# Will this change to a Trainium2 kernel pass its check?

The kernel runs 3 model parts in a row (vith, minicpm2, bitnet) on the 8 cores of one Trainium2 chip. It is written with Tile and Bass and kept as a source tree under src/, which a build step joins into one file. The check builds it, runs it in the instruction-level simulator with the race detector on, and compares the outputs with a reference. The source before the change passes.

## The change

~~~diff
--- a/src/schedule.py
+++ b/src/schedule.py
@@ -30,15 +30,16 @@
     weave(k, "v_kv1", v_qkv.run(k, V1, "vk"), (stream.beside(4), 0, 1), (m_tables.turn(k, banks.TURNS), 0, 1), (b_tables.build(k), 1, 1))
     k.stage = "v_attn"
     mixed, ready = {}, {}
-    q1, oproj0 = v_qkv.run(k, V1, "q", ready, every=5, late=True), v_oproj.run(k, V0, (*banks.PRODUCTS, banks.SUM), mixed, late=True)
-    weave(k, "v_attn", v_attention.run(k, mixed, ready), (q1, 0, 1), (stream.beside(7), 0, 1), (warm(k, banks.SUM, 4, 1), 4, 1), (by(3, oproj0), 7, 1))
+    q1, oproj0 = v_qkv.run(k, V1, "q", ready, every=5, late=True), v_oproj.run(k, V0, (*banks.PRODUCTS, banks.SUM), mixed)
+    weave(k, "v_attn", v_attention.run(k, mixed, ready), (q1, 0, 1), (stream.beside(7), 0, 1), (warm(k, banks.SUM, 4, 1), 4, 1), (by(5, oproj0), 7, 1))
     v_oproj.share(k, V0)
     weave(k, "v_oproj1", v_oproj.run(k, V1, banks=banks.HIGH))
     v_oproj.share(k, V1)
-    weave(k, "v_norm0", v_norms.second(k, V0))
+    keys = [(lo, min(60, lo + 8), (0, 1, 3, 4)[i % 4], i % 2 == 0) for i, lo in enumerate(range(0, 60, 8))]
+    weave(k, "v_keys", b_cache.turns(k, keys[:6]))
+    weave(k, "v_norm0", v_norms.second(k, V0), (warm(k, 5, 3, 2), 0, 1))
     v_norms.share(k, V0)
-    keys = [(lo, min(60, lo + 8), (5, 6, 3, 4)[i % 4], i % 2 == 0) for i, lo in enumerate(range(0, 60, 8))]
-    weave(k, "v_norm1", b_cache.turns(k, keys), (v_norms.second(k, V1), 2, 1), (m_mlp.clear(k), 7, 1))
+    weave(k, "v_norm1", v_norms.second(k, V1), (b_cache.turns(k, keys[6:]), 1, 1), (warm(k, 5, 3, 2), 0, 1), (m_mlp.clear(k), 3, 1))
     v_norms.share(k, V1)
     k.stage = "v_mlp"
     weave(k, "v_up0", v_mlp.up(k, V0), (stream.beside(3), 1, 1))
~~~

## Review

The diff reorders b_cache.turns and v_norms.second and adds two warm calls in src/schedule.py, replaces banks 5 and 6 by 0 and 1, and drops late from v_oproj.run. What does the whole schedule around the hunk look like, and which modules do these names come from?

~~~text
$ cat -n src/schedule.py | sed -n '1,75p'
1	from src.bitnet import cache as b_cache, down as b_down, mix as b_mix, mlp as b_mlp, norms as b_norms, oproj as b_oproj, qkv as b_qkv, rope as b_rope, scores as b_scores, tables as b_tables
2	from src.common import banks, consts, vectors
3	from src.common.matmul import by, warm
4	from src.common.parts import A, B, C, V0, V1
5	from src.common.section import weave
6	from src.minicpm2 import attention as m_attention, mlp as m_mlp, norms as m_norms, oproj as m_oproj, output as m_output, qkv as m_qkv, tables as m_tables
7	from src.vith import attention as v_attention, embed, mlp as v_mlp, norms as v_norms, oproj as v_oproj, output as v_output, qkv as v_qkv
8	STAGES = ["start", "v_qkv", "v_attn", "v_mlp", "m_ab", "m_c", "b_attn", "b_oproj", "b_mlp", "tail", "end"]
9	def _start(k, stream):
10	    embed.load(k)
11	    embed.load_vectors(k)
12	    weave(k, "vectors_clear", vectors.clear(k))
13	    consts.build(k)
14	    stream.now(3)
15	    vectors.load(k)
16	    weave(k, "embed", embed.turn(k))
17	    for half in (V0, V1):
18	        weave(k, f"v_first{half.name}", v_norms.first(k, half), (warm(k, 4, 2, 2), 0, 1))
19	        v_norms.share(k, half)
20	    m_tables.load(k, k.nc.sync)
21	    b_tables.load(k, k.nc.sync)
22	    m_tables.build(k)
23	    weave(k, "warm_start", warm(k, 4, 1, 5))
24	    weave(k, "vectors", vectors.turn(k, 3))
25	    for half in (V0, V1):
26	        weave(k, f"v_bias{half.name}", v_norms.add_bias(k, half, "vith_b_o"))
27	def _vith(k, stream):
28	    k.stage = "v_qkv"
29	    weave(k, "v_qkv0", v_qkv.run(k, V0, "vqk"), (stream.beside(6), 0, 1))
30	    weave(k, "v_kv1", v_qkv.run(k, V1, "vk"), (stream.beside(4), 0, 1), (m_tables.turn(k, banks.TURNS), 0, 1), (b_tables.build(k), 1, 1))
31	    k.stage = "v_attn"
32	    mixed, ready = {}, {}
33	    q1, oproj0 = v_qkv.run(k, V1, "q", ready, every=5, late=True), v_oproj.run(k, V0, (*banks.PRODUCTS, banks.SUM), mixed, late=True)
34	    weave(k, "v_attn", v_attention.run(k, mixed, ready), (q1, 0, 1), (stream.beside(7), 0, 1), (warm(k, banks.SUM, 4, 1), 4, 1), (by(3, oproj0), 7, 1))
35	    v_oproj.share(k, V0)
36	    weave(k, "v_oproj1", v_oproj.run(k, V1, banks=banks.HIGH))
37	    v_oproj.share(k, V1)
38	    weave(k, "v_norm0", v_norms.second(k, V0))
39	    v_norms.share(k, V0)
40	    keys = [(lo, min(60, lo + 8), (5, 6, 3, 4)[i % 4], i % 2 == 0) for i, lo in enumerate(range(0, 60, 8))]
41	    weave(k, "v_norm1", b_cache.turns(k, keys), (v_norms.second(k, V1), 2, 1), (m_mlp.clear(k), 7, 1))
42	    v_norms.share(k, V1)
43	    k.stage = "v_mlp"
44	    weave(k, "v_up0", v_mlp.up(k, V0), (stream.beside(3), 1, 1))
45	    weave(k, "v_down0", v_mlp.down(k, V0), (stream.beside(4), 0, 1))
46	    v_oproj.share(k, V0)
47	    weave(k, "v_up1", v_mlp.up(k, V1, banks=banks.HIGH[:2]), (stream.beside(3), 2, 1))
48	    weave(k, "v_down1", v_mlp.down(k, V1, every=5), (_v0_to_m(k), 1, 1))
49	    m_norms.share(k, A)
50	    m_norms.share(k, B)
51	    v_oproj.share(k, V1)
52	def _v0_to_m(k):
53	    yield from v_output.finish(k, V0)
54	    for part in (A, B):
55	        yield from m_norms.first(k, part, k.dve.count)
56	def _v1_to_m(k):
57	    yield from v_output.finish(k, V1)
58	    yield from m_norms.first(k, C, k.dve.count)
59	def _minicpm2(k, stream):
60	    k.stage = "m_ab"
61	    weave(k, "m_qkva", warm(k, 3, 1, 8), (m_qkv.run(k, A), 0, 1), (m_norms.keep_input(k, A), 0, 1))
62	    weave(k, "m_attna", m_attention.run(k, A), (m_qkv.run(k, B), 0, 1), (stream.beside(8, 2), 0, 1), (v_output.turn(k, V0, (2, 2)), 0, 1))
63	    v_output.store(k, V0)
64	    weave(k, "m_oproja", m_oproj.run(k, A))
65	    m_oproj.share(k, A)
66	    weave(k, "m_firstc", _v1_to_m(k), (m_norms.keep_input(k, B), 3, 1))
67	    m_norms.share(k, C)
68	    weave(k, "m_attnb01", m_attention.run(k, B, (0, 1)), (m_norms.second(k, A), 4, 1), (m_norms.keep_input(k, C), 1, 1), (warm(k, 0, 6, 2), 0, 1), (stream.beside(4), 2, 1))
69	    m_norms.share(k, A)
70	    weave(k, "m_attnb2", m_attention.run(k, B, (2,)), (v_output.turn(k, V1, (2, 2)), 0, 1), (warm(k, 0, 4, 2), 0, 1))
71	    weave(k, "m_gatea", m_mlp.gate_up(k, A, every=12), (stream.beside(3), 0, 1))
72	    v_output.store(k, V1)
73	    weave(k, "m_downa", m_mlp.down(k, A))
74	    m_oproj.share(k, A)
75	    weave(k, "m_oprojb", m_oproj.run(k, B, banks=banks.HIGH))
~~~

Lines 1 to 7 of src/schedule.py map b_cache to src/bitnet/cache.py, warm to src/common/matmul.py and v_norms to src/vith/norms.py. What does b_cache.turns do with each tuple of keys, which bank does it write, and does it hold state that the order of the eight entries needs?

~~~text
$ cat -n src/bitnet/cache.py | sed -n '1,60p'
1	from src.common.section import wait
2	def turns(k, jobs):
3	    nc, free = k.nc, {}
4	    for lo, hi, bank, by_act in jobs:
5	        engine, copy, line = (nc.scalar, nc.scalar.copy, k.act) if by_act else (nc.vector, nc.vector.tensor_copy, k.dve)
6	        if bank in free:
7	            wait(nc.tensor, *free[bank])
8	        ps = k.bank16(bank, 128, (hi - lo) * 128)
9	        for c in range(hi - lo):
10	            tr = nc.tensor.transpose(ps[:, c * 128 : (c + 1) * 128], k.sb["b_kraw"][:, lo + c, :], k.sb["ident"][:])
11	        wait(engine, k.pe, k.pe.mark(tr))
12	        free[bank] = line, line.mark(copy(k.sb["b_kt"][:, lo:hi, :].rearrange("p c s -> p (c s)"), ps))
13	        k.finish(pe=[bank, "b_kraw", "ident"], **{"act" if by_act else "dve": [bank, "b_kt"]})
14	        yield
~~~

src/bitnet/cache.py line 3 creates free anew in each call, and lines 6 to 7 wait only for banks in it; the cut at keys[6:] therefore starts with an empty free. The result shows no other state. For the warm calls in the diff, which bank does warm write in src/common/matmul.py, how does it wait, and what does by do?

~~~text
$ cat -n src/common/matmul.py | sed -n '1,75p'
1	from src.common.section import wait
2	def pipeline(k, groups, banks, take, every=None, late=False, ahead={}):
3	    pe, free, filled, issued = k.nc.tensor, {}, [], 0
4	    def evacuate():
5	        while filled:
6	            g, ps, count = filled.pop(0)
7	            free[banks[g % len(banks)]] = take(g, ps, count)
8	    for g, (rows, cols, products) in enumerate(groups):
9	        if g in ahead:
10	            ahead[g]()
11	        bank = banks[g % len(banks)]
12	        if bank in free:
13	            wait(pe, *free[bank])
14	        ps = k.bank(bank, rows, cols * len(products))
15	        for i, steps in enumerate(products):
16	            for s, (lhsT, rhs) in enumerate(steps):
17	                mm = pe.matmul(ps[:, i * cols : (i + 1) * cols], lhsT=lhsT, rhs=rhs, start=s == 0, stop=s == len(steps) - 1)
18	                issued += 1
19	                if every and issued % every == 0 and (s < len(steps) - 1 or i < len(products) - 1):
20	                    yield
21	        filled.append((g, ps, k.pe.mark(mm)))
22	        if not late:
23	            evacuate()
24	        yield
25	        evacuate()
26	def by(steps, stage):
27	    for i, _ in enumerate(stage):
28	        if i % steps == steps - 1:
29	            yield
30	def warm(k, bank, steps, count):
31	    for step in range(steps):
32	        for _ in range(count):
33	            mm = k.nc.tensor.matmul(k.bank(bank, 128, 512), lhsT=k.sb["ident"][:], rhs=k.sb["filler"][:], start=True, stop=True)
34	        k.pe.mark(mm)
35	        if step == steps - 1:
36	            k.finish(pe=[bank, "ident", "filler"])
37	        yield
~~~

The schedule hands bank numbers to turns, and src/bitnet/cache.py line 8 obtains the tile through k.bank16 while line 13 calls k.finish. Where are bank16, finish, the bank constants and the users of b_kraw and b_kt over the whole of src/?

~~~text
$ grep -rnE 'def (bank16|bank|finish|mark|wait|weave|start|open|by|use|need)\b|b_kraw|b_kt\b|PRODUCTS|banks\.SUM|HIGH =|SUM =|TURNS' src
src/minicpm2/output.py:10:def finish(k, part, half=None):
src/minicpm2/output.py:13:    yield from residual.add(k, k.sb[f"m_x{n}"][:, t, :], rs, banks.SUM, scale=DAMP, copy16=k.sb[f"m_y{n}"][:, t, :], keep=False)
src/minicpm2/mlp.py:2:from src.common.banks import PRODUCTS
src/minicpm2/mlp.py:34:    yield from pipeline(k, groups, PRODUCTS, take, every)
src/minicpm2/mlp.py:35:    k.finish(pe=[*PRODUCTS, "m_wgate", "m_wup", f"m_hall{n}"], act=[*PRODUCTS, "m_gate"], dve=[*PRODUCTS, "m_gate", f"m_hid{n}"])
src/minicpm2/mlp.py:43:def down(k, part, every=None, banks=PRODUCTS, half=None):
src/minicpm2/norms.py:20:def second(k, part, bank=banks.SUM):
src/minicpm2/oproj.py:2:from src.common.banks import PRODUCTS
src/minicpm2/oproj.py:4:def run(k, part, banks=PRODUCTS):
src/schedule.py:30:    weave(k, "v_kv1", v_qkv.run(k, V1, "vk"), (stream.beside(4), 0, 1), (m_tables.turn(k, banks.TURNS), 0, 1), (b_tables.build(k), 1, 1))
src/schedule.py:33:    q1, oproj0 = v_qkv.run(k, V1, "q", ready, every=5, late=True), v_oproj.run(k, V0, (*banks.PRODUCTS, banks.SUM), mixed, late=True)
src/schedule.py:34:    weave(k, "v_attn", v_attention.run(k, mixed, ready), (q1, 0, 1), (stream.beside(7), 0, 1), (warm(k, banks.SUM, 4, 1), 4, 1), (by(3, oproj0), 7, 1))
src/schedule.py:127:        weave(k, f"m_rowsc{first}", m_output.turn(k, C, banks.TURNS, half=first))
src/common/norm.py:62:def scale(k, tag, out, tiles_of, squared, bias=None, bank=banks.SUM):
src/common/section.py:6:    def mark(self, inst):
src/common/section.py:10:def wait(engine, line, count):
src/common/section.py:33:def weave(k, name, main, *others):
src/common/banks.py:1:PRODUCTS = (0, 1)
src/common/banks.py:3:HIGH = (3, 4, 5, 6)
src/common/banks.py:4:SUM = 2
src/common/banks.py:7:TURNS = (6, 7)
src/common/attention.py:6:    return (*banks.SCORES[: len(units)], *banks.TURNS[: len(units)])
src/common/attention.py:40:        ps = k.bank16(banks.TURNS[u % 2], 128, len(unit.starts) * unit.rows)
src/common/attention.py:46:        src = k.bank16(banks.TURNS[u % 2], 128, len(unit.starts) * unit.rows).rearrange("p (c n) -> p c n", n=unit.rows)
src/common/attention.py:53:        pending.append((u % 2, mixes[u](banks.TURNS[u % 2])))
src/common/matmul.py:26:def by(steps, stage):
src/common/kernel.py:9:    def bank(self, i, rows, cols, row0=0, col0=0):
src/common/kernel.py:11:    def bank16(self, i, rows, cols, row0=0, col0=0):
src/common/kernel.py:14:    def finish(self, **used):
src/vith/output.py:6:def finish(k, part):
src/vith/output.py:8:    yield from residual.add(k, k.sb[f"v_x{n}"][:], k.sb[f"v_rs{n}"][:], banks.SUM, copy16=k.sb[f"v_y{n}"][:], keep=False)
src/vith/mlp.py:2:from src.common.banks import PRODUCTS
src/vith/mlp.py:8:def up(k, part, lo=0, hi=HID_TILES, banks=PRODUCTS):
src/vith/mlp.py:27:        HID_TILES, PRODUCTS, ["v_wdown", f"v_hid{n}"], every,
src/vith/qkv.py:1:from src.common.banks import PRODUCTS, SUM
src/vith/qkv.py:37:    yield from pipeline(k, groups, PRODUCTS, take, every, late, ahead)
src/vith/qkv.py:40:        pe=[*PRODUCTS, f"v_hall{part.name}", *[FROM[w][0] for w in what], *([SUM, "v_vt", "ident"] if with_v else [])],
src/vith/qkv.py:41:        **({"act": ["vec", *PRODUCTS, *(["v_vt"] if with_v else []), *(["v_k"] if with_k else [])]} if with_v or with_k else {}),
src/vith/qkv.py:42:        **({"dve": [*PRODUCTS, *(["v_q", "vec"] if with_q else []), *([SUM, "v_v"] if with_v else [])]} if with_v or with_q else {}),
src/vith/norms.py:20:    x_at, x16_at = yield from residual.add(k, x, sb[f"v_rs{n}"][:], banks.SUM, copy16=x16)
(50 lines in all)
~~~

Lines 30 to 37 of src/common/matmul.py show that warm writes 512 columns, marks each group and finishes only at its last step; lines 26 to 29 show that by yields once per steps yields of its stage. bank16 and finish are at src/common/kernel.py lines 11 and 14. The list was cut, so users of b_kraw stay open. What does all of src/common/kernel.py hold, and does finish make the next stage wait?

~~~text
$ grep -rnE '.*' src/common/kernel.py
1:from src.common.hw import BF16
2:from src.common.section import Lines
3:class Kernel:
4:    def __init__(self, tc, ins, outs, arena):
5:        self.tc, self.nc, self.ins, self.outs = tc, tc.nc, ins, outs
6:        self.sb, self.banks = arena, arena.banks
7:        self.lines = Lines(tc)
8:        self.dram = {}
9:    def bank(self, i, rows, cols, row0=0, col0=0):
10:        return self.banks[i][row0 : row0 + rows, col0 : col0 + cols]
11:    def bank16(self, i, rows, cols, row0=0, col0=0):
12:        view = self.banks[i][row0 : row0 + rows, :].bitcast(BF16)
13:        return view[:, col0 : col0 + cols]
14:    def finish(self, **used):
15:        for name, things in used.items():
16:            line = getattr(self, name)
17:            assert line.count, name
18:            listed = self.done.setdefault((line.sem, line.count), [])
19:            listed.extend((self.banks[t] if isinstance(t, int) else self.sb[t])[:] for t in things)
20:    def named(self, *aps):
21:        return [self.sb.name_of[ap.tensor.name] for ap in aps]
~~~

src/common/kernel.py lines 14 to 19 only append banks and tensors to k.done under a line's semaphore and count; they wait for nothing. What does all of src/common/section.py do with done, is weave a critical section, and how does it order one stage after another?

~~~text
$ grep -rnE '.*' src/common/section.py
1:from contextlib import contextmanager
2:SETS = 3
3:class Line:
4:    def __init__(self, tc, name):
5:        self.sem, self.count = tc.alloc_semaphore(name), 0
6:    def mark(self, inst):
7:        inst.then_inc(self.sem, 1)
8:        self.count += 1
9:        return self.count
10:def wait(engine, line, count):
11:    if count:
12:        engine.wait_ge(line.sem, count)
13:class Lines:
14:    def __init__(self, tc):
15:        self.sets = [{n: Line(tc, f"{n}{i}") for n in ("pe", "act", "dve", "pool")} for i in range(SETS)]
16:        self.turn = 0
17:    def next(self):
18:        self.turn += 1
19:        lines = self.sets[self.turn % SETS]
20:        for line in lines.values():
21:            line.count = 0
22:        return lines
23:@contextmanager
24:def section(k, name):
25:    lines = k.lines.next()
26:    k.pe, k.act, k.dve, k.pool = (lines[n] for n in ("pe", "act", "dve", "pool"))
27:    k.done = {}
28:    with k.tc.tile_critical(name=name, done=k.done):
29:        yield
30:        for line in lines.values():
31:            if line.count:
32:                k.done.setdefault((line.sem, line.count), [])
33:def weave(k, name, main, *others):
34:    with section(k, name):
35:        for i, _ in enumerate(main):
36:            for stage, first, every in others:
37:                if i >= first and (i - first) % every == 0:
38:                    next(stage, None)
39:        for stage, _, _ in others:
40:            for _ in stage:
(41 lines in all)
~~~

src/common/section.py lines 24 to 41 give each weave fresh counts, a rotating line set out of three and a tile_critical; leftovers are drained at its end. Hazards named: oproj0 now advances five yields for each turn (by) and evacuates at once, so mixed or banks 0, 1, 2 may be taken too early; banks 0, 1, 3, 4, 5 across sections; k.pe counts mixed with warm. How does src/vith/oproj.py use mixed and its banks?

~~~text
$ cat -n src/vith/oproj.py | sed -n '1,60p'
1	from src.common import exchange, partial
2	from src.common.banks import PRODUCTS
3	from src.common.section import wait
4	from src.vith.config import HEADS, TILES
5	def run(k, part, banks=PRODUCTS, mixed=None, late=False):
6	    sb, n = k.sb, part.name
7	    if mixed is not None:
8	        wait(k.nc.tensor, k.act, mixed[n])
9	    yield from partial.project(
10	        k, part, sb[f"v_part{n}"][:], range(TILES),
11	        lambda s, m: sb["v_wo"][:, s, m * 128 : (m + 1) * 128], lambda s: sb[f"v_mix{n}"][:, s, :],
12	        HEADS, banks, ["v_wo", f"v_mix{n}"], late=late,
13	    )
14	def share(k, part):
15	    exchange.swap(k, k.sb[f"v_rs{part.name}"][:], k.sb[f"v_part{part.name}"][:])
~~~

src/vith/oproj.py line 8 waits on the tensor engine for mixed[n] before any product, through partial.project. The generator starts at main step 7 in both versions, so mixed must be set by then; by(5) only speeds what follows. What does all of src/vith/attention.py yield and store in mixed and ready, and does it use banks 0, 1 or 2?

~~~text
$ grep -rnE '.*' src/vith/attention.py
1:from src.common import attention
2:from src.common.hw import TOKENS
3:from src.common.parts import HALVES, V1
4:from src.common.section import wait
5:from src.vith.config import DIM, HEADS
6:def _score(k, part, j, at, ready):
7:    def go(ps):
8:        if part is V1:
9:            wait(k.nc.tensor, k.dve, ready["q", j])
10:        return k.nc.tensor.matmul(ps, lhsT=k.sb["v_q"][:, j, at : at + 128], rhs=k.sb["v_k"][:, j, :], start=True, stop=True)
11:    return go
12:def _mix(k, part, j, mixed):
13:    sb, pe, n = k.sb, k.nc.tensor, part.name
14:    def go(bank):
15:        ps = k.bank(bank, DIM, part.count)
16:        for c in range(4):
17:            mm = pe.matmul(ps, lhsT=sb["v_v"][:, c, j * DIM : (j + 1) * DIM], rhs=sb[f"v_pt{n}"][:, j, c, :], start=c == 0, stop=c == 3)
18:        done = k.pe.mark(mm)
19:        def take():
20:            wait(k.nc.scalar, k.pe, done)
21:            mixed[n] = k.act.mark(k.nc.scalar.copy(sb[f"v_mix{n}"][:, j, :], ps))
22:            return k.act, mixed[n]
23:        return take
24:    return go
25:def run(k, mixed, ready):
26:    units, mixes = [], {}
27:    for part in HALVES:
28:        for j in range(HEADS):
29:            for i in range(2):
30:                store = k.sb[f"v_pt{part.name}"][:, j, :, i * 128 : (i + 1) * 128]
31:                units.append(attention.Unit(128, TOKENS, _score(k, part, j, part.first + i * 128, ready), range(0, TOKENS, 128), store))
32:            mixes[len(units) - 1] = _mix(k, part, j, mixed)
33:    yield from attention.run(k, units, k.sb["v_p"], k.sb["v_stat"], mixes, by_act=lambda u: u % 2 == 0)
34:    used, names = attention.used_banks(units), ["v_pt0", "v_pt1", "v_p", "v_stat"]
35:    k.finish(pe=[*used, *names, "v_q", "v_k", "v_v", "ident"], act=[*used, *names, "v_mix0", "v_mix1"], dve=[*used, *names])
36:    yield
~~~

src/vith/attention.py line 21 keeps mixed[n] as an act count, and the first oproj0 product stays at main step 7 in both versions; those lines do not show banks 0 to 2 in attention. The moved keys sections also depend on memory. Where are b_kraw, b_kt and filler placed, loaded, released or used over the whole of src/?

~~~text
$ grep -rnE 'b_kraw|b_kt\b|"filler"|m_y. *=|"v_x[01]?"|slot\(|release|m_mlp.clear|def clear|def second' src
src/minicpm2/mlp.py:38:def clear(k):
src/minicpm2/norms.py:20:def second(k, part, bank=banks.SUM):
src/schedule.py:41:    weave(k, "v_norm1", b_cache.turns(k, keys), (v_norms.second(k, V1), 2, 1), (m_mlp.clear(k), 7, 1))
src/common/consts.py:10:    ("filler", (128, 512), BF16, "start", "end"),
src/common/consts.py:20:    g.memset(sb["filler"][:], 0.0)
src/common/vectors.py:25:def clear(k):
src/common/matmul.py:33:            mm = k.nc.tensor.matmul(k.bank(bank, 128, 512), lhsT=k.sb["ident"][:], rhs=k.sb["filler"][:], start=True, stop=True)
src/common/matmul.py:36:            k.finish(pe=[bank, "ident", "filler"])
src/vith/embed.py:35:    k.finish(act=[1, "v_x0", "v_x1"])
src/vith/norms.py:17:def second(k, part):
src/bitnet/plan.py:10:    ("b_kraw", (128, PAIRS, DIM), BF16, "v_qkv", "v_mlp"),
src/bitnet/plan.py:11:    ("b_kt", (128, PAIRS, PAST), BF16, "v_attn", "b_attn"),
src/bitnet/plan.py:56:KEYS = [Load("b_kraw", _pairs("bitnet_k_past"), "v_qkv", cut=6)]
src/bitnet/cache.py:10:            tr = nc.tensor.transpose(ps[:, c * 128 : (c + 1) * 128], k.sb["b_kraw"][:, lo + c, :], k.sb["ident"][:])
src/bitnet/cache.py:12:        free[bank] = line, line.mark(copy(k.sb["b_kt"][:, lo:hi, :].rearrange("p c s -> p (c s)"), ps))
src/bitnet/cache.py:13:        k.finish(pe=[bank, "b_kraw", "ident"], **{"act" if by_act else "dve": [bank, "b_kt"]})
src/bitnet/scores.py:18:            mm = k.nc.tensor.matmul(self.st[:, c : c + 4], lhsT=k.sb["b_kt"][:, pair, :], rhs=q[:, b, h, :], start=True, stop=True)
src/bitnet/scores.py:66:        pe=[*banks, "b_kt", "b_q", "b_prod", "one32", "b_st", "ident32", "ident", "b_p"],
src/bitnet/norms.py:23:def second(k):
~~~

src/bitnet/plan.py lines 10 and 11 keep b_kraw from v_qkv to v_mlp and b_kt from v_attn to b_attn, so placement holds both before and after the move; src/schedule.py has no stream call between lines 34 and 41. What does src/vith/norms.py second yield, which banks does it use, and does it take counts that warm or turns on the pe, act or dve line could alter?

~~~text
$ grep -rnE '.*' src/vith/norms.py
1:from src.common import banks, exchange, norm, residual
2:from src.common.hw import ALU
3:from src.common.vectors import column
4:from src.vith.config import TILES
5:def share(k, part):
6:    exchange.gather(k, k.sb[f"v_hall{part.name}"][:], k.sb[f"v_h{part.name}"][:].rearrange("p t n -> p (t n)"))
7:def first(k, part):
8:    x, tag = k.sb["v_xperm"][:, :, part.slots], f"v{part.name}"
9:    squared = yield from norm.center(k, tag, x, x, k.sb["v_ga"][:])
10:    yield from norm.scale(k, tag, k.sb[f"v_h{part.name}"][:], range(TILES), squared, bias=k.sb["v_ba"][:])
11:def add_bias(k, part, name):
12:    x = k.sb[f"v_x{part.name}"]
13:    bias = norm.along(k.sb["vec"][:, column(name)], part.width)
14:    k.dve.mark(k.nc.vector.tensor_tensor(x[:], x[:], bias, op=ALU.add))
15:    k.finish(dve=[f"v_x{part.name}", "vec"])
16:    yield
17:def second(k, part):
18:    n, sb, tag = part.name, k.sb, f"v{part.name}"
19:    x, x16 = sb[f"v_x{n}"][:], sb[f"v_x16{n}"][:]
20:    x_at, x16_at = yield from residual.add(k, x, sb[f"v_rs{n}"][:], banks.SUM, copy16=x16)
21:    squared = yield from norm.center(k, tag, x, x16, sb["vec"][:, column("vith_g_m")], x_at, x16_at)
22:    yield from norm.scale(k, tag, sb[f"v_h{n}"][:], range(TILES), squared, bias=sb["vec"][:, column("vith_b_m")])
23:    yield from add_bias(k, part, "vith_b_down")
~~~

src/vith/norms.py line 20 passes banks.SUM to residual.add and line 22 leaves norm.scale its default, which the earlier list at src/common/norm.py line 62 gave as banks.SUM. x_at and x16_at are handed to norm.center. Which banks does src/common/norm.py use in center and scale, and are its waits taken from mark results, or from running counts that another generator can change?

~~~text
$ cat -n src/common/norm.py | sed -n '1,80p'
1	from src.common import banks
2	from src.common.hw import ALU, BF16, F32, FN
3	from src.common.section import wait
4	WIDE = 12 * 32
5	_LIVES = (("v0", "start", "v_mlp"), ("v1", "start", "v_mlp"), ("ma", "v_mlp", "m_ab"), ("mb", "v_mlp", "b_attn"), ("mc", "m_ab", "b_mlp"), ("b", "m_c", "end"))
6	ENTRIES = [
7	    (f"nm_{kind}_{name}", (128, size), dtype, first, last)
8	    for name, first, last in _LIVES
9	    for kind, size, dtype in (("sq", WIDE, BF16), ("xg", WIDE, F32), ("row", 64, F32))
10	]
11	def spread(ap, tiles):
12	    return ap.unsqueeze(1).broadcast_to([ap.shape[0], tiles, ap.shape[1]])
13	def along(ap, n):
14	    return ap.unsqueeze(2).broadcast_to([ap.shape[0], ap.shape[1], n])
15	def flat(buffer, tiles, n):
16	    return buffer[:, 0 : tiles * n].rearrange("p (t n) -> p t n", n=n)
17	def column_sums(k, ps, src, tiles):
18	    for i, t in enumerate(tiles):
19	        mm = k.nc.tensor.matmul(ps, lhsT=k.sb["ones"][:], rhs=src[:, t, :], start=i == 0, stop=i == len(tiles) - 1)
20	    return k.pe.mark(mm)
21	def rstd(k, row, ps, width, after):
22	    act = k.nc.scalar
23	    wait(act, k.pe, after)
24	    v = k.act.mark(act.activation(row, ps, FN.Ln, bias=k.sb["eps"][:], scale=1.0 / width))
25	    wait(act, k.act, v)
26	    return k.act.mark(act.activation(row, row, FN.Exp, scale=-0.5))
27	def center(k, tag, x, x16, gain, x_at=0, x16_at=0):
28	    nc, tiles, n = k.nc, x.shape[1], x.shape[2]
29	    sq, xg = (flat(k.sb[f"nm_{kind}_{tag}"], tiles, n) for kind in ("sq", "xg"))
30	    mean = k.bank(banks.LN_STAT, 128, n)
31	    wait(nc.tensor, k.dve, x16_at)
32	    v = column_sums(k, mean, x16, range(tiles))
33	    wait(nc.vector, k.dve, x_at)
34	    wait(nc.vector, k.pe, v)
35	    v = k.dve.mark(nc.vector.scalar_tensor_tensor(xg, spread(mean, tiles), -1.0 / (128 * tiles), x, op0=ALU.mult, op1=ALU.add))
36	    wait(nc.scalar, k.dve, v)
37	    v = k.act.mark(nc.scalar.activation(sq, xg, FN.Square))
38	    wait(nc.vector, k.act, v)
39	    k.dve.mark(nc.vector.tensor_tensor(xg, xg, along(gain, n), op=ALU.mult))
40	    k.finish(pe=[banks.LN_STAT, "ones", *k.named(x16)], dve=[banks.LN_STAT, f"nm_xg_{tag}", *k.named(x, gain)], act=[f"nm_sq_{tag}", f"nm_xg_{tag}"])
41	    yield
42	    return v
43	def runs(tiles_of):
44	    out, first = [], 0
45	    for i in range(1, len(tiles_of) + 1):
46	        if i == len(tiles_of) or tiles_of[i] != tiles_of[i - 1] + 1:
47	            out.append((first, i, tiles_of[first]))
48	            first = i
49	    return out
50	def squares(k, tag, x, gain, tiles_of, x_at=0):
51	    nc, n = k.nc, x.shape[2]
52	    sq = flat(k.sb[f"nm_sq_{tag}"], x.shape[1], n)
53	    xg = flat(k.sb[f"nm_xg_{tag}"], len(tiles_of), n)
54	    wait(nc.scalar, k.dve, x_at)
55	    wait(nc.vector, k.dve, x_at)
56	    squared = k.act.mark(nc.scalar.activation(sq, x, FN.Square))
57	    for first, last, at in runs(tiles_of):
58	        v = k.dve.mark(nc.vector.tensor_tensor(xg[:, first:last, :], x[:, at : at + last - first, :], along(gain[:, first:last], n), op=ALU.mult))
59	    k.finish(act=[f"nm_sq_{tag}", *k.named(x)], dve=[f"nm_xg_{tag}", *k.named(x, gain)])
60	    yield
61	    return squared
62	def scale(k, tag, out, tiles_of, squared, bias=None, bank=banks.SUM):
63	    nc, n, tiles = k.nc, out.shape[2], out.shape[1]
64	    have = max(tiles_of) + 1
65	    sq, xg = flat(k.sb[f"nm_sq_{tag}"], have, n), flat(k.sb[f"nm_xg_{tag}"], tiles, n)
66	    bank = bank if bias is None else banks.LN_STAT
67	    row, ps = k.sb[f"nm_row_{tag}"][:, 0:n], k.bank(bank, 128, n, col0=256)
68	    wait(nc.tensor, k.act, squared)
69	    v = column_sums(k, ps, sq, tiles_of)
70	    v = rstd(k, row, ps, 128 * len(tiles_of), v)
71	    wait(nc.vector, k.act, v)
72	    wait(nc.vector, k.dve, k.dve.count)
73	    if bias is None:
74	        k.dve.mark(nc.vector.tensor_tensor(out, xg, spread(row, tiles), op=ALU.mult))
75	    else:
76	        v = k.dve.mark(nc.vector.tensor_tensor(xg, xg, spread(row, tiles), op=ALU.mult))
77	        wait(nc.vector, k.dve, v)
78	        k.dve.mark(nc.vector.tensor_tensor(out, xg, along(bias, n), op=ALU.add))
79	    k.finish(pe=[bank, "ones", f"nm_sq_{tag}"], act=[bank, "eps", f"nm_row_{tag}"], dve=[f"nm_row_{tag}", f"nm_xg_{tag}", *k.named(out, *([bias] if bias is not None else []))])
80	    yield
~~~

src/common/norm.py lines 30 and 66 put both sums of v_norms.second in banks.LN_STAT, while line 72's k.dve.count only makes the vector engine wait for its own earlier marks. Bank 5 of warm and banks 3 and 4 of keys[6:] run beside it. Which numbers do LN_STAT, SCORES and the other constants have in src/common/banks.py, named by src/common/norm.py line 1?

~~~text
$ grep -rnE '.*' src/common/banks.py
1:PRODUCTS = (0, 1)
2:WIDE = (0, 1, 3, 4)
3:HIGH = (3, 4, 5, 6)
4:SUM = 2
5:LN_STAT = 7
6:SCORES = (3, 4, 5)
7:TURNS = (6, 7)
8:B_QKV, B_OPROJ = 0, 7
9:B_ROPE = (0, 1)
10:B_KEYS, B_ROWS, B_BACK = (2, 3), (4, 5), (6, 7)
11:B_MIX = (7, 5)
12:B_GATE, B_UP, B_HID = 4, 5, 6
13:B_DOWN = 7
~~~

src/common/banks.py shows LN_STAT 7, SUM 2, SCORES 3 to 5 and TURNS 6 and 7. In v_norm1, norms therefore use 7 and the SUM argument 2, warm 5, and keys[6:] 3 and 4. No bank is shared there. Open are the library's cross-section ordering, residual.add, partial.project and m_mlp.clear, which were not read. Does the check confirm that the changed kernel passes?

## Verdict

1. The change moves six key jobs into v_keys, leaves two in v_norm1, adds warm on bank 5, and makes oproj0 evacuate earlier and advance by five.
2. Lost bank wait: src/bitnet/cache.py line 3 empties free per call. keys[:6] uses 0, 1, 3, 4, 0, 1; the repeats meet lines 6 to 7. keys[6:] uses 3 and 4 once each. Banks from v_keys are listed in finish at line 13; ordering of the next section by tile_critical is likely but unread.
3. Shared banks: norm.py lines 30 and 66 use LN_STAT 7, vith/norms.py line 20 passes SUM 2, warm holds 5. They differ from 3 and 4.
4. Counts: norm.py uses returned marks; line 72's larger k.dve.count names vector work already issued. warm marks its last matmul before finish.
5. oproj0: it still starts at main step 7, and oproj.py line 8 waits for mixed. Warm's four turns on bank 2 take steps 4 to 7, listed before oproj0. by(5) issues more afterwards; matmul.py lines 12 to 13 guard reuse. Whether q1 has left banks 0 and 1 is unread, but the first oproj0 product keeps its step.
6. Memory: plan.py lines 10 to 11 keep b_kraw and b_kt through v_attn.
7. The weightiest risk is section ordering and the unread residual.add, partial.project, exchange and clear; they stay open, likely harmless. Most likely the kernel passes.

Forecast: passes.

## The check

~~~text
tile_stack_vith_minicpm2_bitnet.py: 50 modules, 1754 lines
Relative error of output 0 in the simulator: 3.357e-03
Relative error of output 1 in the simulator: 3.805e-03
Relative error of output 2 in the simulator: 6.495e-03
1 passed
~~~

## What the pass rests on

The check passed with output errors 3.357e-03, 3.805e-03 and 6.495e-03, so the forecast held. It does not show which guard matters. In v_keys, jobs 4 and 5 return to banks 0 and 1, and lines 6 to 7 of src/bitnet/cache.py guard that reuse. Does the kernel fail with a data race when that one wait is taken away?

src/bitnet/cache.py line 7 makes the tensor engine wait for the copy that last read a bank. In v_keys, job 4 transposes again into bank 0, which the scalar copy of job 0 reads, and job 5 into bank 1, which the vector copy of job 1 reads. The line 11 wait runs the other way, from tensor to copy. Without line 7 nothing in the function orders these overwrites after the reads, so the race detector should report a data race on bank 0 or 1.

~~~diff
--- a/src/bitnet/cache.py
+++ b/src/bitnet/cache.py
@@ -4,7 +4,7 @@
     for lo, hi, bank, by_act in jobs:
         engine, copy, line = (nc.scalar, nc.scalar.copy, k.act) if by_act else (nc.vector, nc.vector.tensor_copy, k.dve)
         if bank in free:
-            wait(nc.tensor, *free[bank])
+            pass
         ps = k.bank16(bank, 128, (hi - lo) * 128)
         for c in range(hi - lo):
             tr = nc.tensor.transpose(ps[:, c * 128 : (c + 1) * 128], k.sb["b_kraw"][:, lo + c, :], k.sb["ident"][:])
~~~

The build should succeed, and the run should stop with a RaceCondition between a tensor-engine transpose and the scalar or vector copy that reads the same bank, likely bank 0 in v_keys.

~~~text
tile_stack_vith_minicpm2_bitnet.py: 50 modules, 1754 lines
E   concourse.bass_interp.WorkerRaceCondition: Worker process crashed during simulation: 1 (exit code 1), 2 (exit code 1), 3 (exit code 1), 4 (exit code 1), 5 (exit code 1), 6 (exit code 1), 7 (exit code 1), 8 (exit code 1)
E   Worker 1 raised bass_rust.PsumBankConflict: PSUM bank conflict (core 0): PE WRITE(bank0) and the earlier Activation READ(bank0) both use PSUM bank 0, partitions 0-31, and nothing orders them: the earlier instruction is Activation instruction #41 and engine PE is only synchronized with Activation instructions through #40. Two engines may not access one 2048-byte PSUM bank within the same 32-partition quadrant at the same time, reads included and whether or not their bytes overlap (here partitions 0-127 on Activation and 0-127 on PE): the bank is one single-ported RAM per partition and the hardware does not arbitrate. On trn2 the NEFF runs to completion and NRT reports TRAINIUM_NC_ERROR_TYPE_PSUM_COLLISION (NRT_EXEC_COMPLETED_WITH_ERR, code 1004), a colliding read can return corrupted data and a colliding Activation or DVE write is mostly dropped; measured for every pairing of a PE write, an Activation read or write and a DVE read or write in one block, clean across quadrants and across banks. Order the two with a semaphore wait, or put them on different banks. (neuron-cc's schedul
E   Prior Instruction I-1036 : ACT TensorCopy wait:S[load3]>=16 out=[dt.bfloat16@timed_kernel/b_kt_216_set:[[7680, 128], [1, 1024]]] in=[dt.bfloat16@bank0_set:[[1024, 128], [1, 1024]]]  update:S[act1]++1 layer=timed_kernel
E   Current Instruction I-1067 :  PE Matmult out=[dt.bfloat16@bank0_set:[[1024, 128], [1, 128]]] in=[dt.bfloat16@timed_kernel/ident_94_set:[[128, 128], [1, 128]], dt.bfloat16@timed_kernel/b_kraw_215_set+4096:[[7680, 128], [1, 128]]] start_tensor_calc=True stop_tensor_calc=True is_transpose=True tile_size=(128, 128) tile_position=(0, 0)  layer=timed_kernel
E   Prior READ AP: PhysicalAccessPattern(ap=[[1024, 128], [1, 1024]], offset=0, dtype=dt.bfloat16, dynamic_ap_info=None, memref='bank0', memsetref='bank0_set', shape_register=None, bass_ap=None)
E   Current WRITE AP: PhysicalAccessPattern(ap=[[1024, 128], [1, 128]], offset=0, dtype=dt.bfloat16, dynamic_ap_info=None, memref='bank0', memsetref='bank0_set', shape_register=None, bass_ap=None)
E   Prior Instruction Traceback:
E     File "test_sim_stack_vith_minicpm2_bitnet.py", line 1161, in test_tile_stack_vith_minicpm2_bitnet
E       _rtest()
E     File "test_sim_stack_vith_minicpm2_bitnet.py", line 867, in test_tile_stack_vith_minicpm2_bitnet
E       _ret = tile_stack_vith_minicpm2_bitnet_kernel(tc, ins, outs)
E     File "src/main.py:20, in tile_stack_vith_minicpm2_bitnet_kernel
E       schedule__run(k, common_stream__Stream(k, vith_plan__LOADS + bitnet_plan__KEYS + minicpm2_plan__LOADS + bitnet_plan__LOADS, schedule__STAGES))
E     File "src/schedule.py:133, in schedule__run
E       schedule___vith(k, stream)
E     File "src/schedule.py:39, in schedule___vith
E       common_section__weave(k, "v_keys", bitnet_cache__turns(k, keys[:6]))
E     File "src/common/section.py:35, in common_section__weave
E       for i, _ in enumerate(main):
E     File "src/bitnet/cache.py:12, in bitnet_cache__turns
E       free[bank] = line, line.mark(copy(k.sb["b_kt"][:, lo:hi, :].rearrange("p c s -> p (c s)"), ps))
E   Current Instruction Traceback:
E     File "test_sim_stack_vith_minicpm2_bitnet.py", line 1161, in test_tile_stack_vith_minicpm2_bitnet
E       _rtest()
E     File "test_sim_stack_vith_minicpm2_bitnet.py", line 867, in test_tile_stack_vith_minicpm2_bitnet
E       _ret = tile_stack_vith_minicpm2_bitnet_kernel(tc, ins, outs)
E     File "src/main.py:20, in tile_stack_vith_minicpm2_bitnet_kernel
E       schedule__run(k, common_stream__Stream(k, vith_plan__LOADS + bitnet_plan__KEYS + minicpm2_plan__LOADS + bitnet_plan__LOADS, schedule__STAGES))
E     File "src/schedule.py:133, in schedule__run
E       schedule___vith(k, stream)
E     File "src/schedule.py:39, in schedule___vith
E       common_section__weave(k, "v_keys", bitnet_cache__turns(k, keys[:6]))
E     File "src/common/section.py:35, in common_section__weave
E       for i, _ in enumerate(main):
E     File "src/bitnet/cache.py:10, in bitnet_cache__turns
E       tr = nc.tensor.transpose(ps[:, c * 128 : (c + 1) * 128], k.sb["b_kraw"][:, lo + c, :], k.sb["ident"][:])
E   (The other workers' errors are in this exception's `raised`, and on stderr.)
1 failed
~~~

## Why

In src/bitnet/cache.py, `turns` records each bank's last copy in `free`, and line 7 makes the tensor engine wait for it before that call writes the bank again. In `v_keys`, jobs 4 and 5 return to banks 0 and 1; `keys[6:]` starts with an empty `free` but uses banks 3 and 4 once each. The changed kernel passed. With line 7 replaced by `pass`, worker 1 raised PsumBankConflict in `v_keys`: a transpose's write to bank 0 against the earlier scalar copy's read of it. The runs do not isolate the ordering between sections, the added warm calls or the earlier evacuation in `oproj0`. In these runs, reusing a bank within one `turns` call held with the tensor engine's wait on that bank's previous copy and failed without it.

Read before the verdict: src/schedule.py:1-75, src/bitnet/cache.py:1-60, src/common/matmul.py:1-75, src/vith/oproj.py:1-60, src/common/norm.py:1-80.
